# Will this change to a Trainium2 kernel pass its check?

The kernel runs 3 model parts in a row (ast, sdxl, stablelm) on the 8 cores of one Trainium2 chip. It is written with Tile and Bass and kept as a source tree under src/, which a build step joins into one file. The check builds it, runs it in the instruction-level simulator with the race detector on, and compares the outputs with a reference. The source before the change passes.

## The change

~~~diff
--- a/src/common/attend.py
+++ b/src/common/attend.py
@@ -66,6 +66,7 @@
                 self.row(0, 0)
             else:
                 rest.step(name)
+        scores(2)
         self.block(0, 0, 0)
         self.row(0, 1)
         self.block(0, 0, 1)
@@ -78,9 +79,8 @@
         scores(2)
         self.block(0, 2, 0)
         meanwhile()
-        scores(2)
         self.block(0, 2, 1)
-        meanwhile()
+        scores(2)
         self.row(1)
         scores(2)
         for u in range(1, last):
@@ -278,7 +278,7 @@
             ins = nc.tensor.transpose(out[:, tb * P : (tb + 1) * P], mixn.ap[:, tb, :], k.ident[:])
         m = k.pe.tick(ins)
         mixn.give(k.pe)
-        self.place(u, m, out, slice(0, UNIT), self.turn_bank, u >= self.last - 2)
+        self.place(u, m, out, slice(0, UNIT), self.turn_bank, u >= self.last - 1)
         self.after_unit(u)
     def block_turn(self, blocks, bank, done):
         k, nc, u = self.k, self.k.nc, self.last
--- a/src/common/qkv.py
+++ b/src/common/qkv.py
@@ -14,14 +14,16 @@
     p.q_marks = {}
     p.got.pop("v", None)
     banks = [k.arena.banks[i] for i in s.kq_banks]
+    flat_free = [(k.pe, k.pe.at), ex.left("sum")]
     for slots, got in GROUPS:
         if got in hooks:
             hooks[got]()
         if not got:
             own(k, p, s, banks)
-            spread(k, p, slots[0], [(tally, mark) for _, tally, mark in p.h_ready])
+            spread(k, p, slots[0], [*flat_free, *((tally, mark) for _, tally, mark in p.h_ready)])
             continue
-        k.warm(s.warm, k.arena.banks[7])
+        if got != "die_b":
+            k.warm(s.warm, k.arena.banks[5])
         tally, mark = p.got[got]
         tally.wait(T, mark)
         spread(k, p, slots[0], [(tally, mark)])
@@ -59,12 +61,10 @@
             ins = T.matmul(bank.ap[:, :OWN], lhsT=w[:, b * P : (b + 1) * P], rhs=p.hTq[:, 0, c, :], start=n == 0, stop=n == last)
     k.pe.tick(ins)
 def spread(k, p, slot, ready):
-    if slot == 0:
-        ready = [*ready, k.exchange.left("sum")]
-    for tally, mark in ready:
-        tally.wait(k.nc.vector, mark)
-    k.dve.tick(k.nc.vector.tensor_copy(p.h_flat[:, :, slot * OWN : (slot + 1) * OWN], p.hTq[:, slot]))
-    p.flat_mark = k.dve.at
+    for tally, mark in [*ready, (k.pool, k.pool.at)]:
+        tally.wait(k.nc.gpsimd, mark)
+    k.pool.tick(k.nc.gpsimd.tensor_copy(p.h_flat[:, :, slot * OWN : (slot + 1) * OWN], p.hTq[:, slot]))
+    p.flat_mark = k.pool.at
 def block(k, p, s, b, slots, bank):
     w = k.stream.use(f"{s.layer}_kq")
     a, z = slots[0], slots[-1] + 1
@@ -114,7 +114,7 @@
         units, bank, w = s.heads.units, k.arena.banks[s.v_banks[n]], k.stream.use(f"{s.layer}_v")
         out, middle = bank.ap[:, : units * HEAD], s.chunks // 2
         if half == 0:
-            k.dve.wait(nc.tensor, p.flat_mark)
+            k.pool.wait(nc.tensor, p.flat_mark)
             bank.claim(nc.tensor)
         for c in range(middle * half, s.chunks if half else middle):
             h = p.h_flat[:, c, n * P : (n + 1) * P]
--- a/src/sdxl/config.py
+++ b/src/sdxl/config.py
@@ -9,7 +9,7 @@
 Y0_BANKS = ((0, 2, False), (2, 3, True), (3, 4, False), (4, 6, True))
 EPS = 1e-5
 HEADS = Heads(5)
-BANKS = ((0, 1, 2, 3, 6), (5, 4, 3), (0, 1, 2))
-START, LATER = ("v", "v", "own", "q", "far", "v", "row", "v"), (("v",), ("v",), ("q",))
+BANKS = ((0, 1, 2, 3, 6), (5, 4, 6), (0, 1, 2))
+START, LATER = ("v", "v", "own", "q", "far", "v", "row", "v"), (("q",), ("v",), ("v",))
 PIECES = tuple((str(i // 2), 320 * (i % 2), 320 * i, 320) for i in range(4))
 
--- a/src/sdxl/self_attention.py
+++ b/src/sdxl/self_attention.py
@@ -18,8 +18,8 @@
     share(k, p, norm, y0, lambda: k.warm(11, k.arena.banks[1]), buffer=p.hTq)
     p.ones = zero_row(k, p.Q)
     k.warm(1, k.arena.banks[5])
-    k.stream.window(13, k.exchange.left("die_b"))
     kqv(k, p, Split("sdxl", HEADS, CHUNKS, BANKS, START, LATER))
+    k.stream.window(13, k.exchange.left("k"))
 def out(k, p, y0):
     nc, ex = k.nc, k.exchange
     bias, banks = p.wide_of("b_o"), k.arena.banks[0:4]
~~~

## Review

The diff moves the h_flat copies in src/common/qkv.py from the vector engine to gpsimd, changes bank choices, reorders the LATER steps and moves scores() calls. The first look takes lines 1-80 of that file: who writes and reads h_flat, which hooks take marks, and in what order are the groups, the K and Q banks and the V halves issued?

~~~text
$ cat -n src/common/qkv.py | sed -n '1,80p'
1	from src.common.dims import ACTF, ALU, DIE, HEAD, OWN, P, UNIT
2	from src.common.heads import far_plan
3	GROUPS = (((0,), None), ((1,), "pair_a"), ((2,), "die_a"), ((3,), "die_b"))
4	V_CHUNKS = 3
5	class Split:
6	    def __init__(self, layer, heads, chunks, banks, start, later=(), q_on_act=False, bias=None, warm=0):
7	        self.layer, self.heads, self.chunks, self.bias, self.warm, units = layer, heads, chunks, bias, warm, heads.units
8	        self.kq_banks, self.v_banks, self.half_banks = banks
9	        self.start, self.later, self.q_on_act = start, later, q_on_act
10	        self.contents = [("k", u) for u in range(units)] + [("q", u) for u in range(units)]
11	        self.k_blocks = (units + 1) // 2
12	def kqv(k, p, s, hooks={}):
13	    units, ex, T, pool = s.heads.units, k.exchange, k.nc.tensor, k.nc.gpsimd
14	    p.q_marks = {}
15	    p.got.pop("v", None)
16	    banks = [k.arena.banks[i] for i in s.kq_banks]
17	    for slots, got in GROUPS:
18	        if got in hooks:
19	            hooks[got]()
20	        if not got:
21	            own(k, p, s, banks)
22	            spread(k, p, slots[0], [(tally, mark) for _, tally, mark in p.h_ready])
23	            continue
24	        k.warm(s.warm, k.arena.banks[7])
25	        tally, mark = p.got[got]
26	        tally.wait(T, mark)
27	        spread(k, p, slots[0], [(tally, mark)])
28	        last = slots is GROUPS[-1][0]
29	        if last:
30	            for eng in (k.nc.vector, k.nc.scalar):
31	                for sent in map(ex.sent, ("k0", "k")):
32	                    sent.wait(eng, sent.at)
33	        for b in range(s.k_blocks):
34	            mark = block(k, p, s, b, slots, banks[b])
35	            if not last:
36	                continue
37	            evacuate(k, p, s, b, banks[b], mark)
38	            if b == 0:
39	                if "past" in p.got:
40	                    tally, mark = p.got["past"]
41	                    tally.wait(pool, mark)
42	                send(k, p, "k0", far_plan(slice(0, 1), K=p.K), (k.dve,))
43	    p.k_marks = [(k.dve, k.dve.at), (k.act, k.act.at)]
44	    send(k, p, "k", far_plan(slice(1, units), K=p.K))
45	    p.rest = Rest(k, p, s, banks)
46	def send(k, p, name, plan, tallies=None):
47	    for tally in tallies or (k.dve, k.act):
48	        tally.wait(k.nc.gpsimd, tally.at)
49	    k.exchange.send(name, plan, distances=(DIE,))
50	    p.got[name] = k.exchange.got(name)
51	def own(k, p, s, banks):
52	    T, last = k.nc.tensor, len(p.h_ready) - 1
53	    for n, (c, tally, mark) in enumerate(p.h_ready):
54	        tally.wait(T, mark)
55	        w = k.stream.use_chunk(f"{s.layer}_kq", c)
56	        for b, bank in enumerate(banks):
57	            if n == 0:
58	                bank.claim(T)
59	            ins = T.matmul(bank.ap[:, :OWN], lhsT=w[:, b * P : (b + 1) * P], rhs=p.hTq[:, 0, c, :], start=n == 0, stop=n == last)
60	    k.pe.tick(ins)
61	def spread(k, p, slot, ready):
62	    if slot == 0:
63	        ready = [*ready, k.exchange.left("sum")]
64	    for tally, mark in ready:
65	        tally.wait(k.nc.vector, mark)
66	    k.dve.tick(k.nc.vector.tensor_copy(p.h_flat[:, :, slot * OWN : (slot + 1) * OWN], p.hTq[:, slot]))
67	    p.flat_mark = k.dve.at
68	def block(k, p, s, b, slots, bank):
69	    w = k.stream.use(f"{s.layer}_kq")
70	    a, z = slots[0], slots[-1] + 1
71	    out = bank.ap[:, a * OWN : z * OWN].rearrange("p (s t) -> p s t", t=OWN)
72	    for c in range(s.chunks):
73	        ins = k.nc.tensor.matmul(out, lhsT=w[:, c, b * P : (b + 1) * P], rhs=p.hTq[:, a:z, c, :], start=c == 0, stop=c == s.chunks - 1)
74	    return k.pe.tick(ins)
75	def evacuate(k, p, s, b, bank, mark, engines=None):
76	    nc = k.nc
77	    for side, (eng, tally) in enumerate(engines or ((nc.vector, k.dve), (nc.scalar, k.act))):
78	        name, u = s.contents[2 * b + side]
79	        rows = slice(side * HEAD, (side + 1) * HEAD)
80	        k.pe.wait(eng, mark)
~~~

Lines 61-67 of src/common/qkv.py show h_flat copied on vector from hTq; K blocks read hTq directly, and slot 0 alone waits for ex.left("sum"). Open hazards: h_flat or hTq overwritten early, warm writes in bank 5, V bank 6 against K/Q bank 6. How does the rest of the file order START, LATER, the V halves and the bank claims?

~~~text
$ cat -n src/common/qkv.py | sed -n '80,159p'
80	        k.pe.wait(eng, mark)
81	        dst = p.K[0:HEAD, 0, u, :] if name == "k" else p.Q[0:HEAD, u * UNIT : (u + 1) * UNIT]
82	        src, bias = bank.ap[rows, :UNIT], s.bias(b)[rows] if s.bias else None
83	        if eng is nc.vector:
84	            tally.tick(nc.vector.tensor_copy(dst, src) if bias is None else nc.vector.tensor_scalar(dst, src, bias, None, ALU.add))
85	        else:
86	            tally.tick(nc.scalar.copy(dst, src) if bias is None else nc.scalar.activation(dst, src, ACTF.Identity, bias=bias))
87	        if name == "q":
88	            p.q_marks[u] = tally, tally.at
89	        bank.give(tally)
90	class Rest:
91	    def __init__(self, k, p, s, banks):
92	        self.k, self.p, self.s = k, p, s
93	        self.blocks = list(zip(range(s.k_blocks, s.heads.units), banks[s.k_blocks :]))
94	        self.halves = [(n, half) for n in range(V_CHUNKS) for half in range(2)]
95	        self.v_left = k.exchange.left("v")
96	        self.on_sent = None
97	    def step(self, name):
98	        if name == "q":
99	            self.queries()
100	        else:
101	            self.values()
102	        if not (self.blocks or self.halves):
103	            self.p.h_pair_read = (self.k.pe, self.k.pe.at)
104	    def queries(self):
105	        k, s = self.k, self.s
106	        b, bank = self.blocks.pop(0)
107	        mark = block(k, self.p, s, b, range(1, DIE), bank)
108	        evacuate(k, self.p, s, b, bank, mark, 2 * ((k.nc.scalar, k.act) if s.q_on_act else (k.nc.vector, k.dve),))
109	        if not self.blocks:
110	            k.stream.release(f"{s.layer}_kq", mark)
111	    def values(self):
112	        k, p, s, nc = self.k, self.p, self.s, self.k.nc
113	        n, half = self.halves.pop(0)
114	        units, bank, w = s.heads.units, k.arena.banks[s.v_banks[n]], k.stream.use(f"{s.layer}_v")
115	        out, middle = bank.ap[:, : units * HEAD], s.chunks // 2
116	        if half == 0:
117	            k.dve.wait(nc.tensor, p.flat_mark)
118	            bank.claim(nc.tensor)
119	        for c in range(middle * half, s.chunks if half else middle):
120	            h = p.h_flat[:, c, n * P : (n + 1) * P]
121	            ins = nc.tensor.matmul(out, lhsT=h, rhs=w[:, c, :], start=c == 0, stop=c == s.chunks - 1)
122	        if half == 0:
123	            return
124	        k.pe.wait(nc.scalar, k.pe.tick(ins))
125	        self.v_left[0].wait(nc.scalar, self.v_left[1])
126	        k.act.tick(nc.scalar.copy(p.V[:, 0, n, 0:units, 0:HEAD], out.rearrange("p (u e) -> p u e", u=units)))
127	        bank.give(k.act)
128	        k.act.wait(nc.gpsimd, k.act.at)
129	        k.exchange.send("v", far_plan(slice(0, units), V=p.V, chunk=n), distances=(DIE,))
130	        if not self.halves:
131	            k.stream.release(f"{s.layer}_v")
132	            p.v_marks = [(k.act, k.act.at)]
133	            p.got["v"] = k.exchange.got("v")
134	            self.on_sent()
~~~

Lines 90-134 answer the order: queries() pops a K/Q bank past the K blocks and gives it after evacuation, values() claims its V bank at half 0, and V waits for p.flat_mark. With five units V chunk 2 now takes bank 6 after the "q" of LATER. How does src/common/attend.py, the file of the first hunk, interleave scores, blocks, rows and LATER steps, and with which banks?

~~~text
$ cat -n src/common/attend.py | sed -n '1,80p'
1	from src.common.dims import ACTF, ALU, AXIS, BF16, DIE, HEAD, P, SCALE, UNIT
2	from src.common.heads import mix_plan
3	from src.common.tally import Slot
4	def attend(k, p, heads, windows, after_v=None, gelu=True, v_bias=None):
5	    ex, nc = k.exchange, k.nc
6	    att = Attention(k, heads, p)
7	    k.stream.ahead = 3
8	    def v_sent():
9	        k.stream.window(windows[0], ex.left("v"))
10	        if after_v:
11	            after_v()
12	    def after_unit(u):
13	        ex.drain("k0", "k", "v")
14	        for tally in (k.act, k.dve):
15	            tally.wait(nc.gpsimd, tally.at)
16	        last = u == heads.units - 1
17	        ex.send(heads.arrival(u), mix_plan(heads, u, p.mixT, p.mix_in), distances=range(DIE))
18	        if u == 0:
19	            k.stream.window(windows[1], (k.pe, k.pe.at + 8))
20	        if last:
21	            n = ex.sent("past").at // 8
22	            ex.send("past", lambda me, to: [(k.ident[:32, 0:1], k.token[:, n : n + 1])], distances=(DIE,))
23	            p.got["past"] = ex.got("past")
24	    ready = [(k.pool, p.ones), *p.k_marks]
25	    for eng in (nc.scalar, nc.vector):
26	        for name in heads.arrivals():
27	            ex.sent(name).wait(eng, ex.sent(name).at)
28	    p.rest.on_sent = v_sent
29	    att.run(ready, p, after_unit, v_bias)
30	    for name in heads.arrivals():
31	        p.got[name] = ex.got(name)
32	    if gelu:
33	        nc.scalar.preload_act_table(ACTF.Gelu_apprx_tanh)
34	class Attention:
35	    def __init__(self, k, heads, p):
36	        self.k, self.h = k, heads
37	        self.Q, self.K, self.V, self.mixT, self.PT, self.mixn = p.Q, p.K, p.V, p.mixT, p.PT, p.mixn
38	        b = k.arena.banks
39	        self.s_banks, self.t_banks, self.a_bank, self.r_bank = b[0:4], b[4:6], b[6], b[7]
40	        self.turn_bank = Slot(self.r_bank.ap[:HEAD])
41	        self.turn_bank.credits = list(self.r_bank.credits)
42	        self.nm2, self.nmb, self.recs = p.maxima
43	        self.maxima, self.rows, self.row_read, self.t_marks, self.norm_marks = {}, {}, {}, {}, {}
44	        self.scored = self.exps = 0
45	    def run(self, ready, p, after_unit, v_bias):
46	        self.p, self.far_k, self.after_unit, self.v_bias = p, (p.got["k0"], p.got["k"]), after_unit, v_bias
47	        self.q_marks, rest = p.q_marks, p.rest
48	        last = self.last = self.h.units - 1
49	        steps = [(u, tb, half) for u in range(1, last + 1) for tb in range(3) for half in range(2)]
50	        later = list(rest.s.later)
51	        def meanwhile():
52	            if later:
53	                for name in later.pop(0):
54	                    rest.step(name)
55	        def scores(n=1):
56	            for step in steps[:n]:
57	                self.score(*step)
58	            del steps[:n]
59	        for name in rest.s.start:
60	            if name in ("own", "far"):
61	                for tally, mark in ready:
62	                    tally.wait(self.k.nc.tensor, mark)
63	                for tb in range(3):
64	                    self.half(tb, int(name == "far"))
65	            elif name == "row":
66	                self.row(0, 0)
67	            else:
68	                rest.step(name)
69	        self.block(0, 0, 0)
70	        self.row(0, 1)
71	        self.block(0, 0, 1)
72	        meanwhile()
73	        scores(2)
74	        self.block(0, 1, 0)
75	        self.row(0, 2)
76	        self.block(0, 1, 1)
77	        meanwhile()
78	        scores(2)
79	        self.block(0, 2, 0)
80	        meanwhile()
~~~

The same diff hunks reach further down src/common/attend.py than line 80, to the meanwhile() calls and the row order. The open hazards stay h_flat and hTq reuse, warm bank 5 and shared bank 6. Which claims, gives and waits do the scores, block and row methods make between lines 81 and 160?

~~~text
$ cat -n src/common/attend.py | sed -n '81,160p'
81	        scores(2)
82	        self.block(0, 2, 1)
83	        meanwhile()
84	        self.row(1)
85	        scores(2)
86	        for u in range(1, last):
87	            first = u == 1
88	            self.chunk(u, 0)
89	            scores()
90	            self.before_last(u - 1)
91	            self.chunk(u, 1)
92	            if not first:
93	                self.finish(u - 1)
94	            scores()
95	            self.chunk(u, 2)
96	            if first:
97	                self.block_values(0, 0, self.a_bank)
98	            scores()
99	            self.chunk(u, 3)
100	            if first:
101	                self.block_values(0, 1, self.a_bank)
102	            scores()
103	            self.chunk(u, 4)
104	            if first:
105	                self.finish(0)
106	            scores()
107	            if not first:
108	                self.values(u, 0)
109	                self.values(u, 1)
110	            self.row(u + 1)
111	            self.chunk(u, 5)
112	            if first:
113	                self.values(u, 0)
114	                self.values(u, 1)
115	            self.values(u, 2)
116	            self.turn(u - 1)
117	            self.values(u, 3)
118	            scores()
119	        self.block(last, 0, 0)
120	        self.before_last(last - 1)
121	        self.block(last, 0, 1)
122	        self.finish(last - 1)
123	        self.block(last, 1, 0)
124	        self.block_values(last, 0, self.s_banks[0])
125	        self.block(last, 1, 1)
126	        self.turn(last - 1)
127	        self.block(last, 2, 0)
128	        self.block_values(last, 1, self.s_banks[1])
129	        self.block(last, 2, 1)
130	        self.block_values(last, 2, self.s_banks[2])
131	        self.block_turn((0, 1), self.turn_bank, False)
132	        self.block_turn((2,), self.s_banks[3], True)
133	        self.r_bank.credits += self.turn_bank.credits
134	    def query(self, u, tb):
135	        tally, mark = self.q_marks[u]
136	        tally.wait(self.k.nc.tensor, mark)
137	        return self.Q[:, u * UNIT + tb * P : u * UNIT + (tb + 1) * P]
138	    def half(self, tb, half):
139	        k, nc = self.k, self.k.nc
140	        bank = k.arena.banks[self.p.rest.s.half_banks[tb]]
141	        if half == 1:
142	            self.far_k[0][0].wait(nc.tensor, self.far_k[0][1])
143	        q = self.query(0, tb)
144	        bank.claim(nc.tensor)
145	        k.pe.wait(nc.vector, k.pe.tick(nc.tensor.matmul(bank.ap[:, :UNIT], lhsT=q, rhs=self.K[:, half, 0, :], start=True, stop=True)))
146	        k.dve.tick(nc.vector.tensor_reduce(self.nm2[:, 0, tb, half : half + 1], bank.ap[:, :UNIT], axis=AXIS.X, op=ALU.max, negate=True))
147	        bank.give(k.dve)
148	        if half == 1:
149	            k.dve.wait(nc.vector, k.dve.at)
150	            nm = self.nm2[:, 0, tb]
151	            self.maxima[0, tb] = k.dve.tick(nc.vector.tensor_tensor(self.nmb[:, 0, tb : tb + 1], nm[:, 0:1], nm[:, 1:2], op=ALU.min))
152	    def score(self, u, tb, half):
153	        k, nc = self.k, self.k.nc
154	        self.scored += half == 0
155	        first = 2 * ((self.scored + 1) % 2)
156	        pair, q = self.s_banks[first : first + 2], self.query(u, tb)
157	        pair[half].claim(nc.tensor)
158	        if half == 1:
159	            self.far_k[1][0].wait(nc.tensor, self.far_k[1][1])
160	        ins = nc.tensor.matmul(pair[half].ap[:, :UNIT], lhsT=q, rhs=self.K[:, half, u, :], start=True, stop=True)
~~~

Lines 72-85 show four meanwhile() calls and eight scores before the unit loop; the change leaves three meanwhile() calls and ten scores, the first two ahead of block(0, 0, 0). New hazards: a fourth LATER entry lost, S banks claimed in a changed order. Lines 152-160 pick a bank pair by self.scored. How do score's end, block, chunk, row and PT use share these banks?

~~~text
$ cat -n src/common/attend.py | sed -n '160,239p'
160	        ins = nc.tensor.matmul(pair[half].ap[:, :UNIT], lhsT=q, rhs=self.K[:, half, u, :], start=True, stop=True)
161	        if half == 0:
162	            return
163	        k.pe.wait(nc.vector, k.pe.tick(ins))
164	        if u >= 2:
165	            k.pe.wait(nc.vector, self.row_read[u - 2])
166	        src = k.arena.psum[:, first : first + 2, :UNIT]
167	        self.maxima[u, tb] = k.dve.tick(nc.vector.tensor_reduce(self.nmb[:, u % 2, tb : tb + 1], src, axis=AXIS.XY, op=ALU.max, negate=True))
168	        for bank in pair:
169	            bank.give(k.dve)
170	    def row(self, u, block=None):
171	        k, nc = self.k, self.k.nc
172	        blocks = range(3) if block is None else (block,)
173	        k.dve.wait(nc.tensor, self.maxima[u, blocks[-1]])
174	        self.r_bank.claim(nc.tensor)
175	        out = self.r_bank.ap[HEAD : HEAD + 1]
176	        for tb in blocks:
177	            ins = nc.tensor.matmul(out[:, tb * P : (tb + 1) * P], lhsT=self.nmb[:, u % 2, tb : tb + 1], rhs=k.ident[:], start=True, stop=True)
178	        self.row_read[u] = k.pe.tick(ins)
179	        k.pe.wait(nc.scalar, k.pe.at)
180	        a, z = blocks[0] * P, (blocks[-1] + 1) * P
181	        m = k.act.tick(nc.scalar.copy(self.Q[HEAD : HEAD + 1, u * UNIT + a : u * UNIT + z], out[:, a:z]))
182	        for tb in blocks:
183	            self.rows[u, tb] = m
184	        self.r_bank.give(k.act)
185	    def keys(self, u, c):
186	        half, c = divmod(c, 3)
187	        return self.K[:, half, u, c * P : (c + 1) * P]
188	    def exp_bank(self):
189	        self.exps += 1
190	        bank = self.t_banks[self.exps % 2]
191	        bank.claim(self.k.nc.tensor)
192	        return bank
193	    def exp(self, step, ins, bank, src, dst):
194	        k, nc, u = self.k, self.k.nc, step[0]
195	        k.pe.wait(nc.scalar, k.pe.tick(ins))
196	        self.PT[u % 2].claim(nc.scalar)
197	        self.t_marks[step] = k.act.tick(nc.scalar.activation(dst, src, ACTF.Exp, scale=SCALE))
198	        bank.give(k.act)
199	    def chunk(self, u, c):
200	        k, nc = self.k, self.k.nc
201	        k.act.wait(nc.tensor, self.rows[u, 2])
202	        bank = self.exp_bank()
203	        ins = nc.tensor.matmul(bank.ap[:, :UNIT], lhsT=self.keys(u, c), rhs=self.Q[:, u * UNIT : (u + 1) * UNIT], start=True, stop=True)
204	        self.exp((u, c), ins, bank, bank.ap[:, :UNIT], self.PT[u % 2].ap[:, c, :])
205	    def block(self, u, tb, half):
206	        k, nc = self.k, self.k.nc
207	        k.act.wait(nc.tensor, self.rows[u, tb])
208	        bank, q = self.exp_bank(), self.query(u, tb)
209	        for c in range(3):
210	            ins = nc.tensor.matmul(bank.ap[:, c * P : (c + 1) * P], lhsT=self.keys(u, 3 * half + c), rhs=q, start=True, stop=True)
211	        src = bank.ap[:, :UNIT].rearrange("p (c n) -> p c n", c=3)
212	        self.exp((u, tb, half), ins, bank, src, self.PT[u % 2].ap[:, 3 * half : 3 * half + 3, tb * P : (tb + 1) * P])
213	    def wait_values(self, far):
214	        for tally, mark in self.p.v_marks:
215	            tally.wait(self.k.nc.tensor, mark)
216	        if far:
217	            tally, mark = self.p.got["v"]
218	            tally.wait(self.k.nc.tensor, mark)
219	    def sum(self, u, tb, c, out, start, stop):
220	        lhsT, v = self.PT[u % 2].ap[:, c, tb * P : (tb + 1) * P], self.V[:, c // 3, c % 3, u, : HEAD + 1]
221	        return self.k.nc.tensor.matmul(out, lhsT=lhsT, rhs=v, start=start, stop=stop, skip_group_check=True)
222	    def values(self, u, c):
223	        k, n = self.k, HEAD + 1
224	        if c == 0:
225	            self.a_bank.claim(k.nc.tensor)
226	        k.act.wait(k.nc.tensor, self.t_marks[u, c])
227	        for tb in range(3):
228	            ins = self.sum(u, tb, c, self.a_bank.ap[:, tb * n : (tb + 1) * n], (c, tb) == (0, 0), c == 5)
229	        if c == 5:
230	            self.summed(u, ins)
231	    def block_values(self, u, tb, bank):
232	        k, n = self.k, HEAD + 1
233	        col = tb * n if u == 0 else 0
234	        if u or tb == 0:
235	            bank.claim(k.nc.tensor)
236	        for half in range(2):
237	            self.wait_values(half == 1)
238	            k.act.wait(k.nc.tensor, self.t_marks[u, tb, half])
239	            for c in range(3 * half, 3 * half + 3):
~~~

The last hunk of src/common/attend.py alters the last argument of the place() call in the turn code, at lines 278-284, past the range read before. The question on score, block and row runs on. What do finish, turn, place and block_turn claim and give, and what does the changed flag select?

~~~text
$ cat -n src/common/attend.py | sed -n '240,319p'
240	                ins = self.sum(u, tb, c, bank.ap[:, col : col + n], c == 0, c == 5)
241	        if u == 0 and tb == 2:
242	            self.summed(u, ins)
243	        elif u:
244	            m = k.pe.tick(ins)
245	            if tb == 2:
246	                self.PT[u % 2].give(k.pe)
247	            self.divide(u, m, bank, slice(tb, tb + 1))
248	    def summed(self, u, ins):
249	        m = self.k.pe.tick(ins)
250	        self.PT[u % 2].give(self.k.pe)
251	        self.divide(u, m, self.a_bank, slice(0, 3))
252	    def before_last(self, u):
253	        if u:
254	            self.values(u, 4)
255	    def finish(self, u):
256	        if u:
257	            self.values(u, 5)
258	        else:
259	            self.block_values(0, 2, self.a_bank)
260	    def divide(self, u, mark, bank, blocks):
261	        k, nc, count = self.k, self.k.nc, blocks.stop - blocks.start
262	        k.pe.wait(nc.vector, mark)
263	        sums = bank.ap[:, : count * (HEAD + 1)].rearrange("t (b n) -> t b n", b=count)
264	        rec = self.recs[:, u % 2, blocks]
265	        k.dve.wait(nc.vector, k.dve.tick(nc.vector.reciprocal(rec, sums[:, :, HEAD])))
266	        mixn = self.mixn[u % 2]
267	        mixn.claim(nc.vector)
268	        wide = rec.unsqueeze(2).to_broadcast([P, count, HEAD])
269	        k.dve.tick(nc.vector.tensor_tensor(mixn.ap[:, blocks], sums[:, :, :HEAD], wide, op=ALU.mult))
270	        bank.give(k.dve)
271	        self.norm_marks[u] = k.dve.at
272	    def turn(self, u):
273	        k, nc = self.k, self.k.nc
274	        k.dve.wait(nc.tensor, self.norm_marks[u])
275	        self.turn_bank.claim(nc.tensor)
276	        out, mixn = self.turn_bank.ap.bitcast(BF16), self.mixn[u % 2]
277	        for tb in range(3):
278	            ins = nc.tensor.transpose(out[:, tb * P : (tb + 1) * P], mixn.ap[:, tb, :], k.ident[:])
279	        m = k.pe.tick(ins)
280	        mixn.give(k.pe)
281	        self.place(u, m, out, slice(0, UNIT), self.turn_bank, u >= self.last - 2)
282	        self.after_unit(u)
283	    def block_turn(self, blocks, bank, done):
284	        k, nc, u = self.k, self.k.nc, self.last
285	        k.dve.wait(nc.tensor, self.norm_marks[u])
286	        bank.claim(nc.tensor)
287	        out, mixn = bank.ap.bitcast(BF16)[:HEAD], self.mixn[u % 2]
288	        for tb in blocks:
289	            ins = nc.tensor.transpose(out[:, tb * P : (tb + 1) * P], mixn.ap[:, tb, :], k.ident[:])
290	        m = k.pe.tick(ins)
291	        self.place(u, m, out, slice(blocks[0] * P, (blocks[-1] + 1) * P), bank, done)
292	        if done:
293	            mixn.give(k.pe)
294	            self.after_unit(u)
295	    def place(self, u, mark, src, span, bank, on_dve):
296	        k, nc = self.k, self.k.nc
297	        at, src = self.h.mix_col(u), src[:, span]
298	        dst = self.mixT[self.h.mix_rows(u), at + span.start : at + span.stop]
299	        bias = self.v_bias(u) if self.v_bias else None
300	        eng, tally = (nc.vector, k.dve) if on_dve else (nc.scalar, k.act)
301	        k.pe.wait(eng, mark)
302	        if on_dve:
303	            tally.tick(nc.vector.tensor_copy(dst, src) if bias is None else nc.vector.tensor_scalar(dst, src, bias, None, ALU.add))
304	        else:
305	            tally.tick(nc.scalar.copy(dst, src) if bias is None else nc.scalar.activation(dst, src, ACTF.Identity, bias=bias))
306	        bank.give(tally)
~~~

The reads of src/common/attend.py and src/common/qkv.py raise the question whether another layer hands in a fourth LATER entry, a START without an early "q", or hTq and h_flat on shared memory. Which lines of the whole of src/ name Split, kqv, flat_mark, h_flat, hTq, h_pair_read, the later lists or the "sum" count?

~~~text
$ grep -rnE 'Split\(|kqv\(|flat_mark|h_flat|hTq|h_pair_read|LATER|START|[^_]BANKS =|"sum"|\(\("v",' src
src/sdxl/self_attention.py:5:from src.sdxl.config import BANKS, CHUNKS, EPS, HEADS, LATER, PIECES, START, Y0_BANKS
src/sdxl/self_attention.py:18:    share(k, p, norm, y0, lambda: k.warm(11, k.arena.banks[1]), buffer=p.hTq)
src/sdxl/self_attention.py:22:    kqv(k, p, Split("sdxl", HEADS, CHUNKS, BANKS, START, LATER))
src/sdxl/config.py:13:START, LATER = ("v", "v", "own", "q", "far", "v", "row", "v"), (("v",), ("v",), ("q",))
src/sdxl/plan.py:35:        self.hTq, self.h_pair_read = a.shared("sdxl_hTq", [P, DIE, CHUNKS, OWN], BF16), None
src/sdxl/plan.py:36:        self.h_flat = a.shared("h_flat", [P, CHUNKS, UNIT], BF16, tag="sdxl_h_flat")
src/common/arena.py:44:    h_flat=(39680, 7680),
src/common/arena.py:45:    sdxl_hTq=(54528, 7680),
src/common/mlp.py:20:        if p.h_pair_read:
src/common/mlp.py:21:            p.h_pair_read[0].wait(eng, p.h_pair_read[1])
src/common/mlp.py:108:    p.h_pair_read = (k.pe, k.pe.at)
src/common/qkv.py:12:def kqv(k, p, s, hooks={}):
src/common/qkv.py:59:            ins = T.matmul(bank.ap[:, :OWN], lhsT=w[:, b * P : (b + 1) * P], rhs=p.hTq[:, 0, c, :], start=n == 0, stop=n == last)
src/common/qkv.py:63:        ready = [*ready, k.exchange.left("sum")]
src/common/qkv.py:66:    k.dve.tick(k.nc.vector.tensor_copy(p.h_flat[:, :, slot * OWN : (slot + 1) * OWN], p.hTq[:, slot]))
src/common/qkv.py:67:    p.flat_mark = k.dve.at
src/common/qkv.py:73:        ins = k.nc.tensor.matmul(out, lhsT=w[:, c, b * P : (b + 1) * P], rhs=p.hTq[:, a:z, c, :], start=c == 0, stop=c == s.chunks - 1)
src/common/qkv.py:103:            self.p.h_pair_read = (self.k.pe, self.k.pe.at)
src/common/qkv.py:117:            k.dve.wait(nc.tensor, p.flat_mark)
src/common/qkv.py:120:            h = p.h_flat[:, c, n * P : (n + 1) * P]
src/ast/config.py:13:START = ("v", "v", "q", "own", "v", "v", "v", "far", "v", "row")
src/ast/mlp.py:38:        ex.sent("sum").wait(eng, ex.sent("sum").at)
src/ast/mlp.py:64:    ex.send("sum", lambda me, to: [(flat(p.part[:]), flat(p.sums_in[:]))], distances=(1,))
src/ast/mlp.py:76:    tally, mark = k.exchange.got("sum")
src/ast/plan.py:64:        self.hTq = self.hT_all = a.shared("ast_hT", [P, DIE, CHUNKS, OWN], BF16)
src/ast/plan.py:65:        self.h_flat = a.shared("h_flat", [P, CHUNKS, UNIT], BF16, tag="ast_h_flat")
src/ast/plan.py:74:        self.h_pair_read = None
src/ast/attention.py:1:from src.ast.config import BANKS, CHUNKS, EPS, HEADS, NORM_BANKS, PIECES, START
src/ast/attention.py:10:    share(k, p, Norm(EPS, g, b, NORM_BANKS, GROUPS, grouped=GROUP), x, filler, buffer=p.hTq)
src/ast/attention.py:13:    kqv(k, p, Split(f"ast{i}", HEADS, CHUNKS, BANKS, START, q_on_act=True, bias=lambda b: cols.by_layer("b_kq", i, b), warm=1), hooks)
~~~

The grep shows h_flat at bytes 39680 plus 7680 in src/common/arena.py, and Split built twice; src/ast/attention.py:13 passes no later list, so three meanwhile() calls hold the three LATER entries. Line 281 only moves one turn from vector to scalar. Slot is imported from src/common/tally.py. What do Tally.wait, tick, Slot.claim and give really order?

~~~text
$ cat -n src/common/tally.py | sed -n '1,60p'
1	class Tally:
2	    def __init__(self, tc, name):
3	        self.sem = tc.alloc_semaphore(name)
4	        self.at = 0
5	        self.seen = {}
6	    def tick(self, ins, by=1):
7	        ins.then_inc(self.sem, by)
8	        self.at += by
9	        return self.at
10	    def expect(self, by):
11	        self.at += by
12	        return self.at
13	    def wait(self, eng, mark):
14	        if mark > self.seen.get(eng.engine, 0):
15	            eng.wait_ge(self.sem, mark)
16	            self.seen[eng.engine] = mark
17	class Slot:
18	    def __init__(self, ap):
19	        self.ap = ap
20	        self.credits = []
21	    def claim(self, eng):
22	        for tally, mark in self.credits:
23	            tally.wait(eng, mark)
24	        self.credits = []
25	    def give(self, tally, mark=None):
26	        self.credits.append((tally, tally.at if mark is None else mark))
~~~

The grep gave src/common/arena.py:44 for h_flat. The offset is 39680 and the size 7680, so its bytes end at 47360. Which other tiles lie over these bytes, and what does the arena say of how sharers are kept apart in time?

~~~text
$ cat -n src/common/arena.py | sed -n '1,80p'
1	from src.common.dims import BANK, BF16, F32, P
2	from src.common.tally import Slot
3	RING = 91 * 1024
4	KEPT = RING
5	KEPT_PLAN = dict(
6	    ident=(0, 256),
7	    cols=(256, 1024),
8	    wide=(1280, 9216),
9	    x=(10496, 5120),
10	    memT=(15616, 4096),
11	    b_down=(15616, 2560),
12	    xn=(20736, 2560),
13	    hT=(23296, 1920),
14	    mix_in=(25216, 1920),
15	    stats=(27136, 192),
16	    small=(27328, 64),
17	    nm2=(27392, 64),
18	    nmb=(27456, 64),
19	    recs=(27520, 64),
20	    onehot=(27584, 1024),
21	    nmc=(28608, 64),
22	    nmcT=(28672, 1152),
23	    kvc=(29824, 832),
24	    lm_tables=(30656, 512),
25	    lm_cos=(31168, 384),
26	    lm_sin=(31840, 384),
27	    lm_masks=(32512, 512),
28	    idle=(33024, 1024),
29	    lm_shift=(34048, 32),
30	    token=(34112, 64),
31	)
32	KEPT_BYTES = 34176
33	SHARED = KEPT + KEPT_BYTES
34	SHARED_PLAN = dict(
35	    Q=(0, 3840),
36	    K=(3840, 7680),
37	    V=(11520, 3968),
38	    PT0=(15488, 4608),
39	    PT1=(20096, 4608),
40	    mixT=(24704, 2304),
41	    mixn0=(27008, 384),
42	    mixn1=(27392, 384),
43	    ast_hT=(49920, 4608),
44	    h_flat=(39680, 7680),
45	    sdxl_hTq=(54528, 7680),
46	    scratch=(30336, 2304),
47	    KTc=(33280, 2560),
48	    Vs=(27776, 2560),
49	    Vc=(35840, 3840),
50	    mem=(57600, 4096),
51	    q2=(7680, 3840),
52	    PTc=(39680, 3840),
53	    mix_tok=(27904, 2560),
54	    hT_all=(49920, 7680),
55	    sdxl_part=(21760, 7680),
56	    ast_hid=(39680, 4608),
57	    ast_part=(44288, 1536),
58	    ast_sums=(62208, 1536),
59	    sums_in=(39680, 10240),
60	    hid=(57600, 7680),
61	    act0=(65280, 768),
62	    act1=(66048, 768),
63	    lm_hT=(0, 3840),
64	    lm_xres=(3840, 2048),
65	    lm_K=(5888, 3072),
66	    lm_V=(8960, 2112),
67	    lm_K_far=(11520, 3072),
68	    lm_V_far=(14592, 2112),
69	    lm_Q=(16704, 3072),
70	    lm_wv=(29440, 10240),
71	    lm_cos0=(39680, 384),
72	    lm_cos1=(40064, 384),
73	    lm_sin0=(40448, 384),
74	    lm_sin1=(40832, 384),
75	    lm_PT0=(42752, 1344),
76	    lm_PT1=(44096, 1344),
77	    lm_mixT=(45440, 1536),
78	    lm_y=(46976, 2048),
79	    lm_mix_all=(49920, 6144),
80	    lm_vT=(60672, 1536),
~~~

src/sdxl/self_attention.py moves the window of 13 from die_b to k and behind kqv, and src/ast/attention.py:13 runs the same kqv. Which lines of src/ define window, left, warm and use, open the other windows, and set the streaming order and the pool waits that surround it?

~~~text
$ grep -rnE '\.window\(|def (window|left|warm|use|use_chunk|release|send|drain|sent|got|zero_row|share)\b|^(BANKS|NORM_BANKS|HEADS|CHUNKS)|k\.pool\b|self\.pool\b' src
src/sdxl/self_attention.py:21:    k.stream.window(13, k.exchange.left("die_b"))
src/sdxl/self_attention.py:35:    k.stream.window(52, (k.pe, k.pe.at))
src/sdxl/config.py:3:CHUNKS = 10
src/sdxl/config.py:8:NORM_BANKS = ((0, 3, False), (3, 5, True), (5, 8, False), (8, 10, True))
src/sdxl/config.py:11:HEADS = Heads(5)
src/sdxl/config.py:12:BANKS = ((0, 1, 2, 3, 6), (5, 4, 3), (0, 1, 2))
src/sdxl/mlp.py:39:    k.stream.window(17, (k.pe, k.pe.at))
src/sdxl/memory.py:6:        k.pool.wait(nc.gpsimd, k.pool.at)
src/sdxl/memory.py:7:        k.pool.tick(emit())
src/sdxl/memory.py:15:        k.pool.wait(nc.gpsimd, k.pool.at)
src/sdxl/memory.py:16:        k.pool.tick(nc.gpsimd.memset(p.q2[rows, :, side, :], 0.0))
src/sdxl/memory.py:66:def send(k, p):
src/sdxl/cross_attention.py:118:    k.pool.wait(nc.tensor, k.pool.at)
src/sdxl/cross_attention.py:123:    k.stream.window(52)
src/schedule.py:32:        k.stream.window(9)
src/schedule.py:41:        def warm(n=8):
src/common/norm.py:14:        k.pool.tick(k.nc.gpsimd.memset(self.small[:, 7:8], -0.5))
src/common/norm.py:30:    k.pool.wait(nc.gpsimd, k.pool.at)
src/common/norm.py:31:    k.pool.wait(V, k.pool.tick(nc.gpsimd.tensor_tensor(rs, rs, b.small[:, 7:8], op=ALU.pow)))
src/common/section.py:15:        for tally in (k.pe, k.act, k.dve, k.pool):
src/common/core.py:12:        self.pool = Tally(tc, "pool_done")
src/common/core.py:23:    def warm(self, n, bank, cols=512):
src/common/stream.py:34:    def use(self, name, eng=None):
src/common/stream.py:42:    def use_chunk(self, name, c):
src/common/stream.py:47:    def release(self, name, mark=None):
src/common/stream.py:49:    def window(self, kilobytes, *after):
src/common/mlp.py:13:def share(k, p, c, x, filler=None, buffer=None):
src/common/mlp.py:65:            k.stream.window(c.windows[got], k.exchange.left(got))
src/common/mlp.py:72:                k.stream.window(c.windows[unit], (k.pe, k.pe.at))
src/common/consts.py:4:    m = k.pool.tick(nc.gpsimd.memset(ident[:], 1.0))
src/common/consts.py:5:    k.pool.wait(nc.gpsimd, m)
src/common/consts.py:6:    k.pool.tick(
src/common/consts.py:11:    k.ident_mark = k.pool.at
src/common/consts.py:40:        k.pool.wait(nc.tensor, k.ident_mark)
src/common/consts.py:64:def zero_row(k, Q):
src/common/consts.py:67:    k.pool.wait(nc.gpsimd, k.pool.at)
src/common/consts.py:68:    return k.pool.tick(nc.gpsimd.memset(Q[64:65], 0.0))
src/common/exchange.py:15:    def sent(self, name):
src/common/exchange.py:19:    def left(self, name):
src/common/exchange.py:21:    def send(self, name, plan, distances=range(CORES), ends=None):
(71 lines in all)
~~~

src/common/tally.py:13-16 shows plain counts; src/common/arena.py:56, 57 and 59 put ast_hid, ast_part and sums_in over bytes of h_flat. The window question was answered for callers, not for its body. Which banks does ast use against warm bank 5, does warm in src/common/core.py claim it, and what else ticks k.pool or waits on gpsimd?

~~~text
$ grep -rnE '^BANKS|^NORM_BANKS = |def zero_row|zero_row\(|hooks|def warm|bank\.claim\(self|self\.nc\.tensor\.matmul|pool\.tick|wait\((k\.)?nc\.gpsimd|wait\(pool|left\("(sum|k|v)"\)|\{"(die|pair)|dict\((die|pair)' src
src/sdxl/self_attention.py:19:    p.ones = zero_row(k, p.Q)
src/sdxl/config.py:8:NORM_BANKS = ((0, 3, False), (3, 5, True), (5, 8, False), (8, 10, True))
src/sdxl/config.py:12:BANKS = ((0, 1, 2, 3, 6), (5, 4, 3), (0, 1, 2))
src/sdxl/layer.py:20:    tally.wait(k.nc.gpsimd, mark)
src/sdxl/mlp.py:29:        windows={"die": 34, 25: 25},
src/sdxl/mlp.py:32:    tally.wait(k.nc.gpsimd, mark)
src/sdxl/mlp.py:72:                    tally.wait(nc.gpsimd, tally.at)
src/sdxl/memory.py:6:        k.pool.wait(nc.gpsimd, k.pool.at)
src/sdxl/memory.py:7:        k.pool.tick(emit())
src/sdxl/memory.py:13:    k.pe.wait(nc.gpsimd, k.pe.at)
src/sdxl/memory.py:15:        k.pool.wait(nc.gpsimd, k.pool.at)
src/sdxl/memory.py:16:        k.pool.tick(nc.gpsimd.memset(p.q2[rows, :, side, :], 0.0))
src/sdxl/memory.py:67:    k.act.wait(k.nc.gpsimd, p.v_own_mark)
src/schedule.py:41:        def warm(n=8):
src/common/norm.py:14:        k.pool.tick(k.nc.gpsimd.memset(self.small[:, 7:8], -0.5))
src/common/norm.py:29:    k.dve.wait(nc.gpsimd, k.dve.tick(V.tensor_scalar(rs, var, eps, None, ALU.add)))
src/common/norm.py:30:    k.pool.wait(nc.gpsimd, k.pool.at)
src/common/norm.py:31:    k.pool.wait(V, k.pool.tick(nc.gpsimd.tensor_tensor(rs, rs, b.small[:, 7:8], op=ALU.pow)))
src/common/section.py:16:            tally.wait(pool, tally.at)
src/common/core.py:23:    def warm(self, n, bank, cols=512):
src/common/mlp.py:24:        tally.wait(nc.gpsimd, tally.at)
src/common/consts.py:4:    m = k.pool.tick(nc.gpsimd.memset(ident[:], 1.0))
src/common/consts.py:5:    k.pool.wait(nc.gpsimd, m)
src/common/consts.py:6:    k.pool.tick(
src/common/consts.py:64:def zero_row(k, Q):
src/common/consts.py:66:    k.pe.wait(nc.gpsimd, k.pe.at)
src/common/consts.py:67:    k.pool.wait(nc.gpsimd, k.pool.at)
src/common/consts.py:68:    return k.pool.tick(nc.gpsimd.memset(Q[64:65], 0.0))
src/common/attend.py:9:        k.stream.window(windows[0], ex.left("v"))
src/common/attend.py:15:            tally.wait(nc.gpsimd, tally.at)
src/common/attend.py:191:        bank.claim(self.k.nc.tensor)
src/common/qkv.py:12:def kqv(k, p, s, hooks={}):
src/common/qkv.py:18:        if got in hooks:
src/common/qkv.py:19:            hooks[got]()
src/common/qkv.py:41:                    tally.wait(pool, mark)
src/common/qkv.py:48:        tally.wait(k.nc.gpsimd, tally.at)
src/common/qkv.py:63:        ready = [*ready, k.exchange.left("sum")]
src/common/qkv.py:95:        self.v_left = k.exchange.left("v")
src/common/qkv.py:128:        k.act.wait(nc.gpsimd, k.act.at)
src/ast/config.py:9:NORM_BANKS = ((0, 2, False), (2, 3, True), (3, 5, False), (5, 6, True))
(60 lines in all)
~~~

The grep did not print the ast BANKS or the body of warm; it shows zero_row waiting for pe and pool on gpsimd at src/common/consts.py:66-67, and norm.py:14 and 30. Is bank 5 among the ast K/Q banks, who uses it, how does window treat its after marks, and who reads sums_in?

~~~text
$ grep -rnE '^BANKS = |banks\[[5]|range\(n\)|hooks\[|hooks =|, hooks|in after|\*after|zero_row\(k, p|sums_in|kqv\(k' src
src/sdxl/self_attention.py:19:    p.ones = zero_row(k, p.Q)
src/sdxl/self_attention.py:20:    k.warm(1, k.arena.banks[5])
src/sdxl/self_attention.py:22:    kqv(k, p, Split("sdxl", HEADS, CHUNKS, BANKS, START, LATER))
src/sdxl/config.py:12:BANKS = ((0, 1, 2, 3, 6), (5, 4, 3), (0, 1, 2))
src/sdxl/mlp.py:34:    share(k, p, norm, p.x, lambda: k.warm(9, k.arena.banks[5]))
src/sdxl/mlp.py:79:    moves = [(p.part[q : q + n, chunk, :], p.sums_in[row : row + n, slot, :]) for row, n, chunk, q in runs]
src/sdxl/mlp.py:97:            ins = accumulate(k, bank, cols, [(k.ident[:OWN, :OWN], p.sums_in[:, slot, part] if slot else p.part[:OWN, 0, part])])
src/sdxl/plan.py:58:        self.sums_in = a.shared("sums_in", [OWN, 4, WIDTH], BF16)
src/sdxl/cross_attention.py:11:    ready = layer_norm(k, p.x, EPS, NORM_BANKS, g, b, filler=lambda: k.warm(9, k.arena.banks[5]))
src/sdxl/cross_attention.py:12:    k.warm(1, k.arena.banks[5])
src/common/arena.py:59:    sums_in=(39680, 10240),
src/common/core.py:29:        for _ in range(n):
src/common/stream.py:49:    def window(self, kilobytes, *after):
src/common/stream.py:53:            for tally, mark in after:
src/common/mlp.py:46:    k.warm(1, banks[5])
src/common/qkv.py:12:def kqv(k, p, s, hooks={}):
src/common/qkv.py:19:            hooks[got]()
src/ast/config.py:12:BANKS = ((0, 1, 2), (4, 5, 6), (0, 1, 3))
src/ast/layer.py:15:    k.warm(8, k.arena.banks[5])
src/ast/mlp.py:64:    ex.send("sum", lambda me, to: [(flat(p.part[:]), flat(p.sums_in[:]))], distances=(1,))
src/ast/mlp.py:81:            ins = nc.tensor.matmul(out, lhsT=p.sums_in[:, c, :], rhs=k.ident[:], start=False, stop=True, skip_group_check=True)
src/ast/plan.py:78:        self.sums_in = a.shared("ast_sums", [P, CHUNKS, OWN], BF16)
src/ast/attention.py:7:def qkv(k, p, i, x, filler, hooks):
src/ast/attention.py:11:    p.ones = zero_row(k, p.Q) if i else 0
src/ast/attention.py:12:    k.warm(1, k.arena.banks[5])
src/ast/attention.py:13:    kqv(k, p, Split(f"ast{i}", HEADS, CHUNKS, BANKS, START, q_on_act=True, bias=lambda b: cols.by_layer("b_kq", i, b), warm=1), hooks)
src/stablelm/layer.py:36:    biases(k, p, "q", k.arena.banks[5])
src/stablelm/layer.py:43:    bank = k.arena.banks[5]
src/stablelm/layer.py:60:    k.warm(3, k.arena.banks[5])
src/stablelm/inputs.py:6:BANKS = ((0, 5, False), (5, 10, True))
~~~

The last look shows ast K/Q banks 0, 1, 2 and V banks 4, 5, 6, so warm bank 5 holds no open K sum; src/common/mlp.py:46 and ast/attention.py:12 already warm it. sums_in is read by matmul at sdxl/mlp.py:97. The lines did not show how window treats its after marks beyond the loop at stream.py:53.

## Verdict

1. The h_flat copies move from vector to gpsimd. Formerly ready marks and left("sum") guarded slot 0; now flat_free carries the pe mark and left("sum"), plus h_ready. Bytes 39680 to 47360 lie under sums_in, and bytes 39680 to 43520 under PTc (arena.py:52, 59). sums_in is read by matmul (sdxl/mlp.py:97).
2. V waits for flat_mark on k.pool, taken after the last copy. h_pair_read is a later pe mark, so it also covers gpsimd reads of hTq. Each copy waits for k.pool.at before its tick, as consts.py:67 and norm.py:30 do.
3. Q in bank 6 is now evacuated and given before V chunk 2 claims bank 6 (qkv.py:89, 118). The a_bank claim at attend.py:97 follows. Bank 3 is free for scores.
4. Three meanwhile() calls hold the three LATER entries; ast passes none.
5. Ten early scores: q_marks[1] comes from the "q" of START. Step 8, of unit 2, needs row_read[0], set at line 75; step 14 needs row_read[1], set by row(1); step 20 needs row_read[2], set in unit 1.
6. Warm in bank 5: ast K banks are 0, 1, 2, and V claims 5 later.
7. Heaviest risk, still open: the window of 13 now waits for left("k") after kqv. The body of window and the list of weights were not read. The send of k precedes it, so a cycle is unlikely; likely only timing changes.

Forecast: passes.

## The check

~~~text
tile_stack_ast_sdxl_stablelm.py: 37 modules, 2705 lines
Relative error of output 0 in the simulator: 3.935e-03
Relative error of output 1 in the simulator: 4.765e-03
Relative error of output 2 in the simulator: 5.059e-03
1 passed
~~~

## What the pass rests on

The answer to the review is a pass, with three outputs below a relative error of 6e-03. Safety rests on the wait in values() that orders the tensor engine's V matmuls after the gpsimd copies into h_flat. Does anything else order these reads, and with which message does the check stop without the wait?

The changed src/common/qkv.py writes h_flat on gpsimd in spread() and reads it as lhsT of the V matmuls on the tensor engine in values(). The wait for p.flat_mark on k.pool guards that read after write. K blocks read hTq and take no mark of the copies, and START of ast begins with "v", ahead of the wait for p.ones. Without the wait, the first V matmuls should read h_flat with nothing ordering them after the copies, so the race detector should report a conflict on h_flat.

~~~diff
--- a/src/common/qkv.py
+++ b/src/common/qkv.py
@@ -114,7 +114,6 @@
         units, bank, w = s.heads.units, k.arena.banks[s.v_banks[n]], k.stream.use(f"{s.layer}_v")
         out, middle = bank.ap[:, : units * HEAD], s.chunks // 2
         if half == 0:
-            k.pool.wait(nc.tensor, p.flat_mark)
             bank.claim(nc.tensor)
         for c in range(middle * half, s.chunks if half else middle):
             h = p.h_flat[:, c, n * P : (n + 1) * P]
~~~

Data race: the race detector likely stops the run with RaceCondition between a gpsimd tensor_copy into h_flat at spread() and a tensor-engine V matmul in values(), in the first ast attention layer.

~~~text
tile_stack_ast_sdxl_stablelm.py: 37 modules, 2704 lines
E   concourse.bass_interp.WorkerRaceCondition: Worker process crashed during simulation: 1 (exit code 1), 2 (exit code 1), 3 (exit code 1), 4 (exit code 1), 5 (exit code 1), 6 (exit code 1), 7 (exit code 1), 8 (exit code 1)
E   Worker 1 raised bass_rust.RaceCondition: Single-core race (core 0)
E   READ(timed_kernel/ast_h_flat_107) without proper synchronization with prior op WRITE(timed_kernel/ast_h_flat_107) which is Pool instruction #14, but this READ is only synchronized with Pool instructions through #13.
E   Prior Instruction I-1185 :  PL TensorCopy wait:S[pool_done]>=7 out=[dt.bfloat16@timed_kernel/ast_h_flat_107_set:[[2304, 128], [384, 6], [1, 96]]] in=[dt.bfloat16@timed_kernel/ast_hT_106_set:[[2304, 128], [1, 576]]]  update:S[pool_done]++1 layer=timed_kernel
E   Current Instruction I-1774 :  PE Matmult wait:S[load3]>=16 out=[dt.float32@psum_set+2048:[[4096, 128], [1, 192]]] in=[dt.bfloat16@timed_kernel/ring_94_set+2304:[[46592, 128], [1, 192]], dt.bfloat16@timed_kernel/ast_h_flat_107_set:[[2304, 128], [1, 128]]] start_tensor_calc=True stop_tensor_calc=False tile_size=(128, 128) tile_position=(0, 0)  layer=timed_kernel
E   Prior WRITE AP: PhysicalAccessPattern(ap=[[2304, 128], [384, 6], [1, 96]], offset=0, dtype=dt.bfloat16, dynamic_ap_info=None, memref='timed_kernel/ast_h_flat_107', memsetref='timed_kernel/ast_h_flat_107_set', shape_register=None, bass_ap=None)
E   Current READ AP: PhysicalAccessPattern(ap=[[2304, 128], [1, 128]], offset=0, dtype=dt.bfloat16, dynamic_ap_info=None, memref='timed_kernel/ast_h_flat_107', memsetref='timed_kernel/ast_h_flat_107_set', shape_register=None, bass_ap=None)
E   Shadow view of prior WRITE:117
E   Shadow view of current READ:167
E   Prior Instruction Traceback:
E     File "test_sim_stack_ast_sdxl_stablelm.py", line 1161, in test_tile_stack_ast_sdxl_stablelm
E       _rtest()
E     File "test_sim_stack_ast_sdxl_stablelm.py", line 867, in test_tile_stack_ast_sdxl_stablelm
E       _ret = tile_stack_ast_sdxl_stablelm_kernel(tc, ins, outs)
E     File "src/main.py:36, in tile_stack_ast_sdxl_stablelm_kernel
E       schedule__run(tc, ins, outs)
E     File "src/schedule.py:48, in schedule__run
E       ast_layer__run(k, a, warm, more_loads, stages, s)
E     File "src/ast/layer.py:26, in ast_layer__run
E       ast_attention__qkv(k, p, i, x, lambda: (warm(5), p.early.turn(k.arena.banks[0])), dict(pair_a=first_steps, die_a=lambda: p.cols.turn(k.arena.banks[7])))
E     File "src/ast/attention.py:13, in ast_attention__qkv
E       common_qkv__kqv(k, p, common_qkv__Split(f"ast{i}", ast_config__HEADS, ast_config__CHUNKS, ast_config__BANKS, ast_config__START, q_on_act=True, bias=lambda b: cols.by_layer("b_kq", i, b), warm=1), hooks)
E     File "src/common/qkv.py:23, in common_qkv__kqv
E       common_qkv__spread(k, p, slots[0], [*flat_free, *((tally, mark) for _, tally, mark in p.h_ready)])
E     File "src/common/qkv.py:66, in common_qkv__spread
E       k.pool.tick(k.nc.gpsimd.tensor_copy(p.h_flat[:, :, slot * common_dims__OWN : (slot + 1) * common_dims__OWN], p.hTq[:, slot]))
E   Current Instruction Traceback:
E     File "test_sim_stack_ast_sdxl_stablelm.py", line 1161, in test_tile_stack_ast_sdxl_stablelm
E       _rtest()
E     File "test_sim_stack_ast_sdxl_stablelm.py", line 867, in test_tile_stack_ast_sdxl_stablelm
E       _ret = tile_stack_ast_sdxl_stablelm_kernel(tc, ins, outs)
E     File "src/main.py:36, in tile_stack_ast_sdxl_stablelm_kernel
E       schedule__run(tc, ins, outs)
E     File "src/schedule.py:48, in schedule__run
E       ast_layer__run(k, a, warm, more_loads, stages, s)
E     File "src/ast/layer.py:33, in ast_layer__run
E       common_attend__attend(k, p, ast_config__HEADS, windows=(22, 0), v_bias=v_bias)
E     File "src/common/attend.py:29, in common_attend__attend
E       att.run(ready, p, after_unit, v_bias)
E     File "src/common/attend.py:68, in run
...
E     File "src/common/qkv.py:120, in values
E       ins = nc.tensor.matmul(out, lhsT=h, rhs=w[:, c, :], start=c == 0, stop=c == s.chunks - 1)
E   caused by RuntimeError: in instruction I-1774: OpDebugInfo(OpDebugInfoData { op_name: None, tensorizer_id: None, filename: Some("tile_stack_ast_sdxl_stablelm.py"), lineno: Some(1175), bass_funcname: Some("common_qkv__Rest.values"), kernel_name: Some("test_tile_stack_ast_sdxl_stablelm:timed_kernel"), 
E   (The other workers' errors are in this exception's `raised`, and on stderr.)
1 failed
~~~

## Why

In the changed src/common/qkv.py, spread() copies hTq into h_flat on gpsimd and ticks pool_done. values() makes the tensor engine wait on k.pool for p.flat_mark, the mark of the last copy, before its V matmuls read h_flat. The changed kernel passed. With that wait alone removed, worker 1 raised RaceCondition: the matmul's read of ast_h_flat was synchronized with Pool instructions only through #13, while the prior write, a TensorCopy from spread(), was #14. The runs do not isolate the flat_free waits, the bank choices, the LATER order, the early scores or the moved window. In these versions the V reads of h_flat held where the tensor engine waited for the last copy's mark on the copying engine's own tally; the run without that wait failed.

Read before the verdict: src/common/qkv.py:1-80, src/common/qkv.py:80-159, src/common/attend.py:1-80, src/common/attend.py:81-160, src/common/attend.py:160-239, src/common/attend.py:240-319, src/common/tally.py:1-60, src/common/arena.py:1-80.
